# Will this change to a Trainium2 kernel pass its check?

The kernel runs 3 model parts in a row (gemma1b, dsv2, olmo1) on the 8 cores of one Trainium2 chip. It is written with Tile and Bass and kept as a source tree under src/, which a build step joins into one file. The check builds it, runs it in the instruction-level simulator with the race detector on, and compares the outputs with a reference. The source before the change passes.

## The change

~~~diff
--- a/src/dsv2/layer.py
+++ b/src/dsv2/layer.py
@@ -7,39 +7,27 @@
     loads = {name: (w, rows(env, name)) for w, name in ((m.wkv, "w_kv"), (m.wq, "w_q"), (m.lift, "w_lift"))}
     loads["w_o"] = pieces(m.wo, rows(env, "w_o"), (1,))
     return loads
-def fold(nc, s, m, c, w, k, freed, pool=False):
+def fold(nc, s, m, c, w, k, freed):
     g = lambda k: gain(c, "dsv2_g_a")[:, k : k + 1]
     if k + G < TILES:
         term = m.wtmp[:, k % 2, : w.shape[2]]
-        line, engine = (s.pool, nc.gpsimd) if pool else (s.act, nc.scalar)
         if k - 2 in freed:
-            engine.wait_ge(s.dve.sem, freed[k - 2])
-        if pool:
-            made = line.up(nc.gpsimd.tensor_scalar(term, w[:, k + G, :], g(k + G), None, ALU.mult))
-        else:
-            made = line.up(nc.scalar.activation(term, w[:, k + G, :], ACT.Copy, scale=g(k + G)))
-        nc.vector.wait_ge(line.sem, made)
+            nc.scalar.wait_ge(s.dve.sem, freed[k - 2])
+        nc.vector.wait_ge(s.act.sem, s.act.up(nc.scalar.activation(term, w[:, k + G, :], ACT.Copy, scale=g(k + G))))
         freed[k] = s.dve.up(nc.vector.scalar_tensor_tensor(w[:, k, :], w[:, k, :], g(k), term, ALU.mult, ALU.add))
     else:
         freed[k] = s.dve.up(nc.vector.tensor_scalar(w[:, k, :], w[:, k, :], g(k), None, ALU.mult))
-def fold_kv(env, m, tiles):
-    freed = {}
-    return (m.wkv, m.wtmp, env.c.gain), lambda s, i: [fold(env.nc, s, m, env.c, m.wkv, k, freed) for k in tiles(i)]
-def fold_q(env, m, tiles):
-    freed, nc = {}, env.nc
-    def work(s, i):
-        ks = tiles(i)
-        for k in ks:
-            fold(nc, s, m, env.c, m.wq, k, freed, pool=k % 2)
-        part = slice(ks[0], ks[-1] + 1)
-        nc.gpsimd.wait_ge(s.dve.sem, freed[ks[-1]])
-        q = m.wq[:, part, :].rearrange("p k (h e) -> p k h e", h=2)[:, :, :, 128:192]
-        s.pool.up(nc.gpsimd.tensor_copy(m.wqr[:, part, :].rearrange("p k (h e) -> p k h e", h=2), q))
-    return (m.wq, m.wqr, m.wtmp, env.c.gain), work
-def pack_kv(env, m):
+def folding(env, m, q, kv):
+    work = lambda w, tiles, freed: lambda s, i: [fold(env.nc, s, m, env.c, w, k, freed) for k in tiles(i)]
+    return (m.wq, m.wkv, m.wtmp, env.c.gain), work(m.wq, q, {}), work(m.wkv, kv, {})
+def pack(env, m):
+    nc = env.nc
     with env.lanes.section("dsv2.pack", [m.wkv, m.wkr]) as s:
         kv = m.wkv[:, :G, 512:576].unsqueeze(2).to_broadcast([128, G, 2, 64])
-        s.pool.up(env.nc.gpsimd.tensor_copy(m.wkr[:].rearrange("p k (r e) -> p k r e", r=2), kv))
+        s.pool.up(nc.gpsimd.tensor_copy(m.wkr[:].rearrange("p k (r e) -> p k r e", r=2), kv))
+    with env.lanes.section("dsv2.pack", [m.wq, m.wqr]) as s:
+        q = m.wq[:, :G, :].rearrange("p k (h e) -> p k h e", h=2)[:, :, :, 128:192]
+        s.pool.up(nc.gpsimd.tensor_copy(m.wqr[:].rearrange("p k (h e) -> p k h e", h=2), q))
 def lift_loads(env, m):
     out = []
     for name, tensors in (("w_gate", (m.gate0, m.gate1)), ("w_up", (m.up0, m.up1))):
--- a/src/dsv2/queries.py
+++ b/src/dsv2/queries.py
@@ -1,12 +1,12 @@
 from src.common import norms
 from src.common.consts import ACT, ALU
 from src.dsv2.config import FOLDED, GEMMA_TILES as G, SCALE, TILES
-ORDER = ((0, 1, 2), (2, 0, 1))
+ORDER = (2, 0, 1)
 def products(env, m, half):
     nc, b = env.nc, env.banks
     y = (m.yall0, m.yall1)[half]
     with env.lanes.section("dsv2.queries", [y, m.wq, m.wqr, *b[:3]]) as s:
-        for n in ORDER[half]:
+        for n in ORDER:
             for j in range(y.shape[2]):
                 k = FOLDED * half + j
                 w = m.wqr[:, k, :] if n == 2 else m.wq[:, k, 192 * n : 192 * n + 128]
--- a/src/gemma1b/ffn.py
+++ b/src/gemma1b/ffn.py
@@ -25,14 +25,14 @@
     with env.lanes.section("gemma.ffn", uses) as s:
         s.warm()
         moving = lambda k: m.hall0[:, :, k, :] if k < SPLIT else m.hall1[:, :, k - SPLIT, :]
-        ready = _lift(nc, s, m, b[0:6], TILES_ROWS, m.hida, moving, 8 * FIRST, SPLIT)
+        ready = _lift(nc, s, m, b[0:6], TILES_ROWS, m.hida, moving, 8 * FIRST, SPLIT, lambda i: other[1](s, i))
         s.release(m.hall0, m.hall1, m.gate, m.up0, m.up1, m.act, *b[:3])
         out = ffn.in_halves(SPLIT, m.parta0, m.parta1)
-        _lower(nc, s, m, b[3:7], range(TILES), m.hida, out, ready, 8 * FIRST, (SPLIT, m.parta0, m.parta1), lambda i: other[1](s, i))
-def lift_piece(env, m, first, last, banks=(0, 1, 2), other=((), None)):
+        _lower(nc, s, m, b[3:7], range(TILES), m.hida, out, ready, 8 * FIRST, (SPLIT, m.parta0, m.parta1), lambda i: other[2](s, i))
+def lift_piece(env, m, first, last, banks=(0, 1, 2)):
     nc, lanes, b = env.nc, env.lanes, [env.banks[i] for i in banks]
-    with lanes.section("gemma.lift", [m.hallc, m.gate, m.up0, m.up1, m.act, m.hidb, *b[: min(3, last - first)], *other[0]]) as s:
-        _lift(nc, s, m, b[0:3], TILES_ROWS[first:last], m.hidb, lambda k: m.hallc[:, :, k, :], 8 * (OWN - FIRST), between=other[1] and (lambda i: other[1](s, i)))
+    with lanes.section("gemma.lift", [m.hallc, m.gate, m.up0, m.up1, m.act, m.hidb, *b[: min(3, last - first)]]) as s:
+        _lift(nc, s, m, b[0:3], TILES_ROWS[first:last], m.hidb, lambda k: m.hallc[:, :, k, :], 8 * (OWN - FIRST))
 def lower_piece(env, m, first, last):
     nc, lanes, b = env.nc, env.lanes, env.banks
     with lanes.section("gemma.lower", [m.hidb, (m.down0, m.down1)[first // SPLIT], (m.down0, m.down1)[(last - 1) // SPLIT], m.partb, *b[3 : 3 + min(3, last - first)]]) as s:
--- a/src/schedule.py
+++ b/src/schedule.py
@@ -90,10 +90,11 @@
     stream.gate()
     down0, down1 = g_layer.lower_loads(env, g)
     more = d_layer.attention_loads(env, d)
-    stream.run((down0, [more["w_kv"]], down1, [more["w_q"]], [more["w_lift"]]))
+    stream.run(([more["w_q"]], down0, [more["w_kv"]], down1, [more["w_lift"]]))
     d_ffn.prepare(env, d.gate0, d.gate1, d.up0)
     d_keys.prepare(env, d)
-    g_ffn.first(env, g, d_layer.fold_kv(env, d, lambda i: [i] if i < 5 else range(5, 9) if i == 8 else []))
+    q, kv = {3: (0, 1), 4: (2, 3), 5: (4, 5), 6: (6, 7, 8)}, {4: (0,), 5: (1,), 6: (2,), 7: (3,), 8: range(4, 9)}
+    g_ffn.first(env, g, d_layer.folding(env, d, lambda i: q.get(i, ()), lambda i: kv.get(i, ())))
 def dsv2_attention(env, d, g, o):
     nc, tc, stream = env.nc, env.tc, env.stream
     lifts = d_layer.lift_loads(env, d)
@@ -104,7 +105,7 @@
         stream.gate()
         more = d_layer.attention_loads(env, d)
         stream.batch(lifts[0])
-        d_layer.pack_kv(env, d)
+        d_layer.pack(env, d)
         g_ffn.lift_piece(env, g, 0, 4)
         nc.scalar.preload_act_table_set(LOG_EXP)
         g_fold.run(env, g, False, d.y0a)
@@ -116,10 +117,11 @@
         stream.gate()
         stream.run((more["w_o"], *([load] for load in lifts[1:3])))
         nc.scalar.preload_act_table_set(GELU)
-        g_ffn.lift_piece(env, g, 4, 7, (3, 4, 0), d_layer.fold_q(env, d, lambda i: ((0, 1, 2), (3, 4, 5), (6, 7, 8))[i]))
+        g_ffn.lift_piece(env, g, 4, 7, banks=(3, 4, 0))
         d_ffn.prepare(env, d.up1)
         d_ffn.prepare_lower(env, d)
-        stream.batch(lifts[3])
+        k = o_layer.loads(env, o)["k"]
+        stream.run(([lifts[3]], k[:1], k[1:2], k[2:3], k[3:]))
         nc.scalar.preload_act_table_set(LOG_EXP)
         d_queries.squares(env, d)
         d_queries.products(env, d, 0)
@@ -142,6 +144,8 @@
         r.gather(3, d.h2a[:])
         g_ffn.lower_piece(env, g, 0, 9)
         d_attn_out.run(env, d, True)
+        stream.gate()
+        stream.batch(*d_layer.lower_loads(env, d)[0])
         r.gather(4, d.h2b[:])
         r.scatter(5, g.partb[:])
         stream.arrival(env.lanes, d.hall2b, g.arrived)
@@ -149,14 +153,13 @@
 def dsv2_ffn(env, d, o):
     stream = env.stream
     stream.gate()
-    stream.run(d_layer.lower_loads(env, d))
     more = o_layer.loads(env, o)
-    for loads in (more["k"][:2], more["k"][2:], more["qkv"][:1], more["qkv"][1:], more["v"], more["wo"]):
-        stream.batch(*loads)
+    stream.run((d_layer.lower_loads(env, d)[1], more["qkv"][:1], more["qkv"][1:], more["v"], more["wo"]))
     d_ffn.lift(env, d)
+    o_cache.run(env, o, 0)
+    o_cache.run(env, o, 1, banks=(3, 4, 7))
     d_ffn.pack_more(env, d)
-    d_ffn.lift_piece(env, d, 0, 2)
-    d_ffn.lift_piece(env, d, 2, 4)
+    d_ffn.lift_piece(env, d, 0, 1)
     d_ffn.lower(env, d)
 def tail(env, g, d, o, outs):
     nc, tc = env.nc, env.tc
@@ -164,22 +167,23 @@
     into = [d.sumsa[:], o.hall[:], o.mixall[:], d.sumsb0[:], d.sumsb1[:], o.res[:], y0[:], y1[0][:], y1[1][:], o.rows[:]]
     with Round(tc, into) as r:
         r.scatter(0, d.parta[:])
-        d_ffn.lift_piece(env, d, 4, 6)
+        d_ffn.lift_piece(env, d, 1, 3)
         nc.scalar.preload_act_table_set(LOG_EXP)
         g_fold.start(env, g, True)
         d_fold.first(env, d)
-        o_cache.run(env, o, 0)
+        o_cache.run(env, o, 2)
         o_entry.start(env, o, d.y1t)
-        o_cache.run(env, o, 1, banks=(3, 4, 5))
+        o_cache.run(env, o, 3, banks=(3, 4, 5))
         o_entry.finish(env, o)
         r.gather(1, o.h[:])
         r.scatter(5, d.y1t[:, :, 0:6].rearrange("p (s n) t -> p s n t", s=8))
-        o_cache.run(env, o, 2)
         g_fold.finish(env, g, True, env.c.y0t)
-        o_cache.run(env, o, 3, banks=(3, 4, 5))
+        nc.scalar.preload_act_table_set(SILU)
+        d_ffn.lift_piece(env, d, 3, 6)
         g_output.rows(env, g)
         g_output.own(env, g, y0)
         r.to_rank0(6, g.nat[:48, :], g_output.place(y0))
+        nc.scalar.preload_act_table_set(LOG_EXP)
         d_ffn.lower_piece(env, d, 0, 8)
         r.scatter(3, d.partb0[:])
         on_rank0(tc, lambda: g_output.store(env, y0, outs[0]))
~~~

## Review

The change moves folding into the first Gemma feed-forward section and moves several loads. Which files make up src/, and where are the layout and stream sources?

~~~text
$ wc -l src/*
     1 src/NAME
   206 src/build.py
    22 src/common/arena.py
    37 src/common/consts.py
    11 src/common/env.py
    40 src/common/exchange.py
    75 src/common/ffn.py
    17 src/common/leave.py
    17 src/common/norms.py
    43 src/common/order.py
   123 src/common/setup.py
    25 src/common/softmax.py
    47 src/common/stream.py
    14 src/common/tables.py
    32 src/dsv2/attn_out.py
     9 src/dsv2/config.py
    74 src/dsv2/ffn.py
    16 src/dsv2/fold.py
    37 src/dsv2/keys.py
    37 src/dsv2/latent.py
    54 src/dsv2/layer.py
    51 src/dsv2/mix.py
    13 src/dsv2/output.py
    72 src/dsv2/plan.py
    46 src/dsv2/queries.py
    22 src/dsv2/scores.py
    45 src/gemma1b/attn_out.py
    11 src/gemma1b/config.py
    51 src/gemma1b/entry.py
    39 src/gemma1b/ffn.py
    36 src/gemma1b/fold.py
    29 src/gemma1b/heads.py
    40 src/gemma1b/keys.py
    18 src/gemma1b/layer.py
    24 src/gemma1b/mix.py
    16 src/gemma1b/output.py
    68 src/gemma1b/plan.py
    27 src/gemma1b/queries.py
    30 src/gemma1b/scores.py
    17 src/main.py
    23 src/olmo1/cache.py
     9 src/olmo1/config.py
    26 src/olmo1/entry.py
    11 src/olmo1/layer.py
    22 src/olmo1/mix.py
    25 src/olmo1/output.py
    35 src/olmo1/plan.py
    41 src/olmo1/scores.py
    29 src/olmo1/token.py
   203 src/schedule.py
  2016 total
~~~

The list of files named src/dsv2/plan.py with 72 lines as a likely place of the tiles the change touches. Where are the DeepSeek tiles wq, wkv, wtmp, wqr and the lower weights placed?

~~~text
$ cat -n src/dsv2/plan.py | sed -n '1,72p'
1	from src.common.arena import BF16, CONST, F32, WEIGHT as W, WORK as A
2	TABLE = {
3	    "wkv": (W + 69312, [128, 16, 576], BF16),
4	    "wq": (W + 87744, [128, 16, 384], BF16),
5	    "wqr": (W + 100032, [128, 9, 128], BF16),
6	    "lift": (W + 104128, [128, 4, 512], BF16),
7	    "wo": (W + 108224, [128, 2, 2048], BF16),
8	    "gate0": (W + 116480, [128, 5568], BF16),
9	    "gate1": (W + 127616, [128, 5568], BF16),
10	    "up0": (W, [128, 5568], BF16),
11	    "up1": (W + 11136, [128, 5568], BF16),
12	    "down0": (W + 22272, [128, 6, 1024], BF16),
13	    "down1": (W + 34560, [128, 6, 1024], BF16),
14	    "wkr": (A + 25152, [128, 9, 128], BF16),
15	    "wtmp": (A + 39712, [128, 2, 576], F32),
16	    "y0a": (CONST + 5536, [128, 9, 32], BF16),
17	    "yall0": (W + 138752, [128, 8, 5, 32], BF16),
18	    "yall1": (W + 141312, [128, 8, 4, 32], BF16),
19	    "sqall": (W + 143360, [128, 9, 256], BF16),
20	    "rsq": (A + 53952, [128, 2], F32),
21	    "xga": (A + 13280, [128, 16, 6], F32),
22	    "xgb": (A + 13664, [128, 16, 26], F32),
23	    "sq": (A + 15328, [128, 9, 32], BF16),
24	    "sqa": (A + 15328, [128, 16, 6], BF16),
25	    "sqb": (A + 15520, [128, 16, 26], BF16),
26	    "lv": (A + 13280, [128, 4, 256], BF16),
27	    "rs": (A + 17376, [128, 32], F32),
28	    "lat": (A + 17504, [128, 5, 32], BF16),
29	    "latg": (A + 17824, [128, 4, 32], F32),
30	    "lsq": (A + 18336, [128, 4, 32], BF16),
31	    "lrs": (A + 18592, [128, 32], F32),
32	    "mixa": (A + 18720, [128, 2, 48], BF16),
33	    "mixb": (A + 18912, [128, 2, 208], BF16),
34	    "latall": (A + 29920, [128, 8, 5, 32], BF16),
35	    "q": (A + 32480, [128, 3, 256], BF16),
36	    "kn": (A + 34016, [128, 2, 256], BF16),
37	    "kr": (A + 16352, [128, 2, 256], BF16),
38	    "v": (A + 36064, [128, 2, 256], BF16),
39	    "t": (A + 47008, [128, 2, 256], F32),
40	    "kt": (A + 20736, [128, 2, 256], F32),
41	    "sm": (W + 146944, [128, 4, 256], F32),
42	    "st": (A + 53888, [128, 16], F32),
43	    "p": (W + 138752, [128, 4, 256], BF16),
44	    "inv": (W + 140800, [128, 2, 256], F32),
45	    "pt": (W + 144896, [128, 2, 2, 256], BF16),
46	    "partx": (A + 37088, [128, 8, 16, 6], BF16),
47	    "part0": (A + 38624, [128, 8, 8, 26], BF16),
48	    "part1": (A + 41952, [128, 8, 8, 26], BF16),
49	    "sumsx": (A + 22848, [128, 8, 16, 6], BF16),
50	    "sums0": (A + 24384, [128, 8, 8, 26], BF16),
51	    "sums1": (A + 27712, [128, 8, 8, 26], BF16),
52	    "x1": (A + 32480, [128, 16, 32], F32),
53	    "h2a": (A + 16352, [128, 16, 6], BF16),
54	    "h2b": (A + 16544, [128, 16, 26], BF16),
55	    "hall2a": (A + 3328, [128, 8, 16, 6], BF16),
56	    "hall2b": (A + 4864, [128, 8, 16, 26], BF16),
57	    "ha": (A + 17504, [128, 16, 48], BF16),
58	    "hb0": (A + 37088, [128, 8, 208], BF16),
59	    "hb1": (A + 40416, [128, 8, 208], BF16),
60	    "act": (A + 34560, [128, 3, 208], F32),
61	    "hida": (A + 19744, [128, 6, 48], BF16),
62	    "hidb": (A, [128, 6, 208], BF16),
63	    "parta": (A + 23232, [128, 8, 16, 6], BF16),
64	    "sumsa": (A + 24768, [128, 8, 16, 6], BF16),
65	    "partb0": (A + 37920, [128, 8, 8, 26], BF16),
66	    "partb1": (A + 41248, [128, 8, 8, 26], BF16),
67	    "sumsb0": (A + 44576, [128, 8, 8, 26], BF16),
68	    "sumsb1": (A + 47904, [128, 8, 8, 26], BF16),
69	    "y1t": (A + 51232, [128, 16, 32], BF16),
70	    "nat0": (A + 23232, [128, 1024], BF16),
71	    "nat1": (A + 20736, [128, 1024], BF16),
72	}
~~~

src/dsv2/plan.py lines 3 to 15 showed wkv at WEIGHT+69312, wq at WEIGHT+87744, wqr at WEIGHT+100032 and wtmp at WORK+39712. Open hazards: wtmp shared by two folds, Activation order, OLMo k loaded in an earlier phase. OLMo k is now loaded during the DeepSeek attention. Where does src/olmo1/plan.py place k and the other OLMo tiles?

~~~text
$ cat -n src/olmo1/plan.py | sed -n '1,35p'
1	from src.common.arena import BF16, F32, WEIGHT as W, WORK as A
2	TABLE = {
3	    **{f"k{i}": (W + 71424 + 6144 * i, [128, 24, 128], BF16) for i in range(4)},
4	    "v": (W + 46848, [128, 96, 128], BF16),
5	    "wq": (W + 96000, [128, 16, 256], BF16),
6	    "wk": (W + 104192, [128, 16, 256], BF16),
7	    "wv": (W + 138752, [128, 16, 256], BF16),
8	    "wo0": (W + 112384, [128, 8, 256], BF16),
9	    "wo1": (W + 146944, [128, 8, 256], BF16),
10	    "mean": (A + 3264, [128, 6], F32),
11	    "cen": (A + 2496, [128, 16, 6], F32),
12	    "cg": (A + 2880, [128, 16, 6], F32),
13	    "sq": (A + 20320, [128, 16, 6], BF16),
14	    "rs": (A + 20704, [128, 8], F32),
15	    "h": (A + 20512, [128, 16, 6], BF16),
16	    "hall": (A + 13280, [128, 8, 16, 6], BF16),
17	    "qk": (A + 14816, [128, 192], BF16),
18	    "turned": (A + 15200, [128, 192], F32),
19	    "qr": (A + 15968, [128, 192], BF16),
20	    "vt": (A + 16352, [128, 96], F32),
21	    "prod": (A + 16736, [128, 96], F32),
22	    "s": (A + 17120, [128, 96], F32),
23	    "st": (A + 17504, [128, 16], F32),
24	    "p": (A + 17568, [128, 128], BF16),
25	    "inv": (A + 17824, [128, 96], F32),
26	    "pt": (A + 18336, [128, 96], BF16),
27	    "new": (A + 18528, [128, 128], F32),
28	    "t": (A + 19040, [128, 96], F32),
29	    "mix": (A + 19424, [128, 2, 48], BF16),
30	    "mixall": (A + 52256, [128, 8, 2, 48], BF16),
31	    "res": (A + 30400, [128, 8, 2, 6], BF16),
32	    "yt": (A + 30592, [128, 96], BF16),
33	    "rows": (A + 7424, [128, 1792], BF16),
34	    "y": (A + 31296, [128, 256], BF16),
35	}
~~~

The DeepSeek plan gave the offsets, and the change swaps calls of stream.batch for stream.run and adds one gate. What do gate, run, batch and arrival in src/common/stream.py wait on?

~~~text
$ cat -n src/common/stream.py | sed -n '1,47p'
1	class Stream:
2	    DEPTH = 8
3	    def __init__(self, tc):
4	        self.tc, self.turn = tc, 0
5	        self.sems = [tc.alloc_semaphore(f"stream{i}") for i in range(self.DEPTH)]
6	        self.lines = {name: tc.alloc_semaphore(name) for name in ("pace", "left")}
7	        self.counts, self.last, self.need = dict.fromkeys(self.lines, 0), "pace", None
8	    def tick(self):
9	        self._tick(self.tc.nc.tensor, "pace")
10	    def _tick(self, engine, name):
11	        engine.nop().then_inc(self.lines[name], 1)
12	        self.counts[name] += 1
13	        self.last = name
14	    def sent(self, lanes, pause=()):
15	        with lanes.section("sent", list(pause[:1])) as s:
16	            s.pool.up(self.tc.nc.gpsimd.nop())
17	            for t in pause:
18	                self.tc.nc.gpsimd.wait_ge(s.pool.sem, s.pool.n)
19	                s.pool.up(self.tc.nc.gpsimd.memset(t[:], 0.0))
20	            self._tick(self.tc.nc.gpsimd, "left")
21	    def arrival(self, lanes, tensor, scratch):
22	        with lanes.section("arrival", [tensor, scratch]) as s:
23	            got = s.pool.up(self.tc.nc.gpsimd.tensor_copy(scratch[0:1, 0:1], tensor[0:1, 0, 0, 0:1]))
24	            self.tc.nc.gpsimd.wait_ge(s.pool.sem, got)
25	            self._tick(self.tc.nc.gpsimd, "left")
26	    def gate(self, ahead=False):
27	        name = "pace" if ahead else self.last
28	        self.need = self.lines[name], self.counts[name] + ahead
29	    def batch(self, *loads, queue=None):
30	        queue = queue or self.tc.nc.sync
31	        sem = self.sems[self.turn % self.DEPTH]
32	        loads = list(loads)
33	        tensors = list({id(load[0]): load[0] for load in loads}.values())
34	        with self.tc.tile_critical(name=f"load{self.turn}", done={(sem, 16 * len(loads)): [t[:] for t in tensors]}):
35	            if self.need:
36	                queue.wait_ge(*self.need)
37	                self.need = None
38	            for tensor, source, *dst in loads:
39	                queue.dma_start(dst[0] if dst else tensor[:], source).then_inc(sem, 16)
40	        self.turn += 1
41	    def run(self, batches):
42	        for loads in batches:
43	            self.batch(*loads)
44	def pieces(tensor, source, cuts, dst=None):
45	    dst = tensor[:] if dst is None else dst
46	    edges = [0, *cuts, source.shape[1]]
47	    return [(tensor, source[:, a:z, :], dst[:, a:z, :]) for a, z in zip(edges, edges[1:])]
~~~

The change passes folding callbacks to two helper calls, _lift and _lower, in src/gemma1b/ffn.py, at parameters whose meaning is not visible in the change. Where do _lift and _lower pass those callbacks on?

~~~text
$ cat -n src/gemma1b/ffn.py | sed -n '1,39p'
1	from src.common import ffn
2	from src.common.consts import ACT
3	from src.gemma1b.config import FIRST, HIDDEN_TILES, LATE, OWN, SPLIT, TILES
4	TILES_ROWS = [(i, rows) for i, (_, rows) in enumerate(HIDDEN_TILES)]
5	AT = [at for at, _ in HIDDEN_TILES]
6	ROWS = [rows for _, rows in HIDDEN_TILES]
7	def _lift(nc, s, m, banks, tiles, hid, moving, columns, split=0, between=None):
8	    return ffn.lift(
9	        nc, s, banks, tiles, TILES,
10	        lambda i, k: m.gate[:, k, AT[i] : AT[i] + ROWS[i]],
11	        lambda i, k: m.up0[:, k, AT[i] : AT[i] + ROWS[i]] if k < LATE else m.up1[:, k - LATE, AT[i] : AT[i] + ROWS[i]],
12	        moving,
13	        ACT.Gelu_apprx_tanh, lambda i: m.act[:, i, :], lambda i: hid[: ROWS[i], i, :], columns, split, between=between,
14	    )
15	def _lower(nc, s, m, banks, outs, hid, out, ready, columns, halves=None, between=None):
16	    down = lambda n, k: m.down0[: ROWS[k], k, 128 * n : 128 * n + 128] if n < SPLIT else m.down1[: ROWS[k], k, 128 * (n - SPLIT) : 128 * (n - SPLIT) + 128]
17	    ffn.lower(
18	        nc, s, banks, outs, len(ROWS), down,
19	        lambda k: hid[: ROWS[k], k, :], ready,
20	        out, columns, lambda bank: bank.rearrange("p (c t) -> p c t", c=8), halves, between,
21	    )
22	def first(env, m, other):
23	    nc, b = env.nc, env.banks
24	    uses = [m.hall0, m.hall1, m.gate, m.up0, m.up1, m.down0, m.down1, m.act, m.hida, m.parta0, m.parta1, *b[:7], *other[0]]
25	    with env.lanes.section("gemma.ffn", uses) as s:
26	        s.warm()
27	        moving = lambda k: m.hall0[:, :, k, :] if k < SPLIT else m.hall1[:, :, k - SPLIT, :]
28	        ready = _lift(nc, s, m, b[0:6], TILES_ROWS, m.hida, moving, 8 * FIRST, SPLIT)
29	        s.release(m.hall0, m.hall1, m.gate, m.up0, m.up1, m.act, *b[:3])
30	        out = ffn.in_halves(SPLIT, m.parta0, m.parta1)
31	        _lower(nc, s, m, b[3:7], range(TILES), m.hida, out, ready, 8 * FIRST, (SPLIT, m.parta0, m.parta1), lambda i: other[1](s, i))
32	def lift_piece(env, m, first, last, banks=(0, 1, 2), other=((), None)):
33	    nc, lanes, b = env.nc, env.lanes, [env.banks[i] for i in banks]
34	    with lanes.section("gemma.lift", [m.hallc, m.gate, m.up0, m.up1, m.act, m.hidb, *b[: min(3, last - first)], *other[0]]) as s:
35	        _lift(nc, s, m, b[0:3], TILES_ROWS[first:last], m.hidb, lambda k: m.hallc[:, :, k, :], 8 * (OWN - FIRST), between=other[1] and (lambda i: other[1](s, i)))
36	def lower_piece(env, m, first, last):
37	    nc, lanes, b = env.nc, env.lanes, env.banks
38	    with lanes.section("gemma.lower", [m.hidb, (m.down0, m.down1)[first // SPLIT], (m.down0, m.down1)[(last - 1) // SPLIT], m.partb, *b[3 : 3 + min(3, last - first)]]) as s:
39	        _lower(nc, s, m, b[3:6], range(first, last), m.hidb, lambda n: m.partb[:, :, n, :], (), 8 * (OWN - FIRST))
~~~

The change to src/gemma1b/ffn.py hands its callbacks on to helper functions, and src/common/ffn.py holds 75 lines of shared code. Which waits and counts do the shared lift and lower loops use?

~~~text
$ cat -n src/common/ffn.py | sed -n '1,75p'
1	from src.common.consts import ALU
2	def lift(nc, s, banks, tiles, depth, gate, up, moving, act_fn, act, hidden, columns, split=0, tick=None, between=None):
3	    pe, sc, dve = s.pe, s.act, s.dve
4	    ring, counts, fulls = 3 if split else len(banks), [], {}
5	    def products(bank, at, w, m, ks):
6	        for k in ks:
7	            last = nc.tensor.matmul(bank[: w(m, k).shape[-1], at : at + columns], w(m, k), moving(k), start=k == 0, stop=k == depth - 1)
8	        return last
9	    if split:
10	        for ks in (range(split), range(split, depth)):
11	            for i, (m, _) in enumerate(tiles[:ring]):
12	                products(banks[2 * i], 0, gate, m, ks)
13	                last = products(banks[2 * i + 1], 0, up, m, ks)
14	                if ks[-1] == depth - 1:
15	                    fulls[i] = pe.up(last)
16	                elif i == 0 and tick:
17	                    tick()
18	    for i, (m, rows) in enumerate(tiles):
19	        wide = split and i < ring
20	        bank, second = (banks[2 * i], banks[2 * i + 1]) if wide else (banks[i % ring],) * 2
21	        at = 0 if wide else 256
22	        if not wide:
23	            if i >= ring:
24	                nc.tensor.wait_ge(dve.sem, counts[i - ring])
25	            products(bank, 0, gate, m, range(depth))
26	            fulls[i] = pe.up(products(bank, 256, up, m, range(depth)))
27	        if between:
28	            between(i)
29	        nc.scalar.wait_ge(pe.sem, fulls[i])
30	        if i >= ring:
31	            nc.scalar.wait_ge(dve.sem, counts[i - ring])
32	        lit = sc.up(nc.scalar.activation(act(i % ring)[:rows, :columns], bank[:rows, :columns], act_fn))
33	        nc.vector.wait_ge(sc.sem, lit)
34	        counts.append(dve.up(nc.vector.tensor_tensor(hidden(m), act(i % ring)[:rows, :columns], second[:rows, at : at + columns], ALU.mult)))
35	    return counts
36	def lower(nc, s, banks, outs, depth, down, hidden, ready, out, columns, view, halves=None, between=None):
37	    pe, sc, dve = s.pe, s.act, s.dve
38	    ring, freed, last_of = len(banks), [], {}
39	    def product(i, n, k):
40	        return nc.tensor.matmul(banks[i % ring][:, :columns], down(n, k), hidden(k), start=k == 0, stop=k == depth - 1)
41	    early = outs[: ring - 1] if ready else ()
42	    for i, n in enumerate(early):
43	        for k in range(depth - 1):
44	            if i == 0:
45	                nc.tensor.wait_ge(dve.sem, ready[min(max(k, 2), depth - 2)])
46	            product(i, n, k)
47	    for i, n in enumerate(outs):
48	        if i >= ring:
49	            line, count = freed[i - ring]
50	            nc.tensor.wait_ge(line.sem, count)
51	        if i == 0 and ready:
52	            nc.tensor.wait_ge(dve.sem, ready[depth - 1])
53	        for k in range(depth - 1 if i < len(early) else 0, depth):
54	            last = product(i, n, k)
55	        full, bank = pe.up(last), banks[i % ring]
56	        if i % 2:
57	            nc.vector.wait_ge(pe.sem, full)
58	            freed.append((dve, dve.up(nc.vector.tensor_copy(out(n), view(bank[:, :columns])))))
59	        else:
60	            nc.scalar.wait_ge(pe.sem, full)
61	            freed.append((sc, sc.up(nc.scalar.copy(out(n), view(bank[:, :columns])))))
62	        last_of[freed[-1][0]] = freed[-1][1]
63	        if halves and n in (halves[0] - 1, outs[-1]):
64	            for line, count in last_of.items():
65	                s.free(line, count, halves[1] if n < halves[0] else halves[2])
66	        if between:
67	            between(i)
68	def in_halves(split, first, second):
69	    return lambda n: first[:, :, n, :] if n < split else second[:, :, n - split, :]
70	def fold(nc, pe, ident, into, parts, tick=None):
71	    for r in range(8):
72	        last = nc.tensor.matmul(into, ident[:, :], parts(r), start=r == 0, stop=r == 7)
73	        if tick and r == 0:
74	            tick()
75	    return pe.up(last)
~~~

In src/common/ffn.py lines 42 to 60, PE waits for the DVE hidden counts and Activation waits for PE. src/olmo1/plan.py line 3 puts k2 and k3 at WEIGHT+83712 to 96000, partly inside wq, and src/schedule.py calls products later. Does src/common/arena.py give these tables the same bytes?

~~~text
$ cat -n src/common/arena.py | sed -n '1,22p'
1	from types import SimpleNamespace
2	from concourse import mybir
3	BF16, F32 = mybir.dt.bfloat16, mybir.dt.float32
4	CONST, WORK, WEIGHT, END = 0, 7616, 61696, 212800
5	class Arena:
6	    def __init__(self, nc, stack):
7	        self.nc = nc
8	        self.base = -(-nc.sbuf_base // 64) * 64
9	        self.slab = stack.enter_context(nc.sbuf_tensor("arena", [128, END // 4], F32, align_bytes=64))
10	        assert nc.sbuf_base - self.base >= END, (nc.sbuf_base, self.base)
11	        self.banks = [stack.enter_context(nc.psum_tensor(f"bank{i}", [128, 512], F32)) for i in range(8)]
12	    def lay(self, prefix, table):
13	        out = {}
14	        for name, (at, shape, dtype) in table.items():
15	            size = 2 if dtype == BF16 else 4
16	            for n in shape[1:]:
17	                size *= n
18	            assert at % 32 == 0 and at + size <= END, (prefix, name, at, size)
19	            out[name] = self.nc.alloc_sbuf_tensor_at(f"{prefix}_{name}", shape, dtype, offset=self.base + at)
20	        return SimpleNamespace(**out)
21	def half(bank):
22	    return bank[:, :].bitcast(BF16)
~~~

src/common/arena.py line 19 places tiles as raw bytes in one slab, so k2 and k3 do share bytes with wq. The change to src/dsv2/queries.py leaves wq and wqr in the section of products. Which bytes of wq does it read?

~~~text
$ cat -n src/dsv2/queries.py | sed -n '1,46p'
1	from src.common import norms
2	from src.common.consts import ACT, ALU
3	from src.dsv2.config import FOLDED, GEMMA_TILES as G, SCALE, TILES
4	ORDER = ((0, 1, 2), (2, 0, 1))
5	def products(env, m, half):
6	    nc, b = env.nc, env.banks
7	    y = (m.yall0, m.yall1)[half]
8	    with env.lanes.section("dsv2.queries", [y, m.wq, m.wqr, *b[:3]]) as s:
9	        for n in ORDER[half]:
10	            for j in range(y.shape[2]):
11	                k = FOLDED * half + j
12	                w = m.wqr[:, k, :] if n == 2 else m.wq[:, k, 192 * n : 192 * n + 128]
13	                last = nc.tensor.matmul(b[n][:, :256], w, y[:, :, j, :], start=k == 0, stop=k == G - 1)
14	        s.pe.up(last)
15	def squares(env, m):
16	    with env.lanes.section("dsv2.squares", [m.yall0, m.yall1, m.sqall]) as s:
17	        for y, tiles in ((m.yall0, slice(0, FOLDED)), (m.yall1, slice(FOLDED, G))):
18	            s.act.up(norms.squares(env.nc, m.sqall[:, tiles, :].rearrange("p k (c j) -> p c k j", c=8), y[:]))
19	def _roots(env, s, m, bank):
20	    nc, c = env.nc, env.c
21	    for q in range(2):
22	        for k in range(G):
23	            twice = k + G < TILES
24	            last = nc.tensor.matmul(bank[:, q : q + 1], m.sqall[:, k, 128 * q : 128 * q + 128], c.weights2[:, twice : twice + 1], start=k == 0, stop=k == G - 1)
25	    return s.pe.up(last)
26	def turn(env, m):
27	    nc, c, b = env.nc, env.c, env.banks
28	    uses = [m.q, m.t, m.sqall, m.rsq, c.turn32, c.cos2, c.sin2, c.weights2, c.eps, *b[:4], b[7]]
29	    with env.lanes.section("dsv2.turn", uses) as s:
30	        pe, act, dve, pool = s.pe, s.act, s.dve, s.pool
31	        wide, order = (lambda ap: ap.rearrange("p (c j) -> p c j", c=8)), (lambda ap: ap.rearrange("p (j c) -> p c j", c=8))
32	        got = act.up(nc.scalar.activation(m.q[:, 2, :], b[2][:, :256], ACT.Copy, scale=SCALE))
33	        sums = _roots(env, s, m, b[7])
34	        nc.tensor.wait_ge(act.sem, got)
35	        swapped = pe.up(nc.tensor.matmul(b[3][:, :256], c.turn32[:, :], m.q[:, 2, :], start=True, stop=True))
36	        nc.gpsimd.wait_ge(act.sem, got)
37	        with_cos = pool.up(nc.gpsimd.tensor_tensor(wide(m.t[:, 0, :]), wide(m.q[:, 2, :]), order(c.cos2[:]), ALU.mult))
38	        nc.vector.wait_ge(pe.sem, swapped)
39	        t = dve.up(nc.vector.tensor_tensor(wide(m.t[:, 1, :]), wide(b[3][:, :256]), order(c.sin2[:]), ALU.mult))
40	        for n in (0, 1):
41	            act.up(nc.scalar.activation(m.q[:, n, :], b[n][:, :256], ACT.Copy, scale=SCALE))
42	        root = norms.root(nc, s, m.rsq[:], b[7][:, 0:2], c.eps[:, 4:5], (pe, sums), scale=1.0 / 2048)
43	        nc.vector.wait_ge(dve.sem, t)
44	        nc.vector.wait_ge(pool.sem, with_cos)
45	        dve.up(nc.vector.tensor_tensor(m.q[:, 2, :], m.t[:, 0, :], m.t[:, 1, :], ALU.add))
46	        s.free(act, root, m.rsq)
~~~

src/dsv2/queries.py line 12 reads wq rows k below 9 at 192n to 192n+128. The source shows tile_critical in the load batches. Which pages of docs describe tile_critical and its rules on order and on reused memory?

~~~text
$ grep -rnE 'tile_critical|manual_schedule' docs
(library or docs, not printed)
~~~

docs/trainium-docs/programming-models/02-tile.md lines 118 to 176 cover sections. How does done treat overlapping tiles, reused semaphores and waits?

~~~text
$ cat -n docs/trainium-docs/programming-models/02-tile.md | sed -n '116,186p'
(library or docs, not printed)
~~~

For sections with done=, 02-tile.md counts two tensors as aliases if alloc_sbuf_tensor_at put them on common bytes under different names: except between instructions of the same body, Tile orders their accesses as it would overlapping ones to a single tensor. With done=, an increment of a listed semaphore, unless it comes from another core, waits for the full count of the section before it. Where do the library sources deal with a read through one tensor of bytes another tensor has written?

~~~text
$ grep -rnE 'now another|another tensor|stale read|uninitiali[sz]ed read|overlapp?ing tensor|alloc_sbuf_tensor_at' lib/concourse
(library or docs, not printed)
~~~

The grep over lib/concourse pointed to lib/concourse/bass_interp_rust.pyi line 462. What does that line make of a read of bytes that another tensor wrote?

~~~text
$ cat -n lib/concourse/bass_interp_rust.pyi | sed -n '445,485p'
(library or docs, not printed)
~~~

lib/concourse/bass_interp_rust.pyi lines 461 to 463 say that a read of bytes last written through another tensor raises by default. The overlap of k2 and k3 with wq remains. Does the changed kernel stop at the read of wq in products?

## Verdict

1. The change folds wq inside gemma.ffn, packs wqr afterwards, and loads OLMo k0 to k3 behind lifts[3], before d_queries.products.
2. Before, k was loaded in dsv2_ffn (src/schedule.py 153-155), after products.
3. wtmp is shared by two folds with separate freed records. PE waits for the DVE count ready[6] (src/common/ffn.py 51-52), Activation waits for PE (60), and the kv fold follows from i=4, so the q reads are finished. This hazard is closed.
4. With done=, this core's increment of a stream semaphore used again waits for the full count of the section before it (02-tile.md), here a count of DMA completions. Each k load, in a section with done=, also starts only once earlier code has finished with the tensors the load accesses (02-tile.md). No cycle was found here.
5. Tail overlaps were not all worked through.
6. Decisive: k2 covers WEIGHT+83712 to 89856 and k3 89856 to 96000 (24*128*2 = 6144 bytes each). wq starts at 87744, with 768 bytes per row, so rows 0 to 8 end at 94656. Products reads these rows for n=0 and n=1. wq and the k tiles are placed by alloc_sbuf_tensor_at under different names, so at the edges of a section with done= Tile orders their accesses as it would overlapping ones to a single tensor (02-tile.md): the matmuls wait for the k loads and then read key bytes through wq. By default such a read, of bytes that another tensor wrote last, raises (bass_interp_rust.pyi). wqr at 100032 is intact, so n=2 likely passes and n=0 fails.

Forecast: bad read.

## The check

~~~text
tile_stack_gemma1b_dsv2_olmo1.py: 48 modules, 1851 lines
E   concourse.bass_interp.WorkerFailure: Worker process crashed during simulation: 1 (exit code 1), 2 (exit code 1), 3 (exit code 1), 5 (exit code 1), 6 (exit code 1), 7 (exit code 1), 8 (exit code 1)
E   Worker 1 raised RuntimeError: Attempt to read data for sbuf tensor timed_kernel/dsv2_wq_177 (id: 90) accessed memory that's potentially conflicting with
E     - timed_kernel/olmo_k2_247 (debug: Some(OpDebugInfo(OpDebugInfoData { op_name: None, tensorizer_id: None, filename: Some("tile_stack_gemma1b_dsv2_olmo1.py"), lineno: Some(22), bass_funcname: Some("common_arena__Arena.lay"), kernel_name: Some("test_tile_stack_gemma1b_dsv2_olmo1:timed_kernel"), 
E    [len(self.mem_ids) = 205]
E   caused by RuntimeError: in instruction I-1677: OpDebugInfo(OpDebugInfoData { op_name: None, tensorizer_id: None, filename: Some("tile_stack_gemma1b_dsv2_olmo1.py"), lineno: Some(753), bass_funcname: Some("dsv2_queries__products"), kernel_name: Some("test_tile_stack_gemma1b_dsv2_olmo1:timed_kernel"), 
E   (The other workers' errors are in this exception's `raised`, and on stderr.)
1 failed
~~~

## Finding the cause

The output answers yes: worker 1 raised in products because its read of dsv2_wq met bytes of olmo_k2. Which lines of the changed src/schedule.py issue the k loads, and where do the two products calls stand after them?

~~~text
$ cat -n src/schedule.py | sed -n '97,168p'
97	    g_ffn.first(env, g, d_layer.folding(env, d, lambda i: q.get(i, ()), lambda i: kv.get(i, ())))
98	def dsv2_attention(env, d, g, o):
99	    nc, tc, stream = env.nc, env.tc, env.stream
100	    lifts = d_layer.lift_loads(env, d)
101	    with Round(tc, [g.sumsa0[:], g.sumsa1[:], d.yall0[:], d.yall1[:], d.latall[:]]) as r:
102	        r.scatter(0, g.parta0[:])
103	        r.scatter(1, g.parta1[:])
104	        stream.sent(env.lanes)
105	        stream.gate()
106	        more = d_layer.attention_loads(env, d)
107	        stream.batch(lifts[0])
108	        d_layer.pack(env, d)
109	        g_ffn.lift_piece(env, g, 0, 4)
110	        nc.scalar.preload_act_table_set(LOG_EXP)
111	        g_fold.run(env, g, False, d.y0a)
112	        r.gather(2, d.y0a[:, :FOLDED, :])
113	        r.gather(3, d.y0a[:, FOLDED:, :])
114	        d_latent.run(env, d)
115	        r.gather(4, d.lat[:])
116	        stream.sent(env.lanes, [g.pause])
117	        stream.gate()
118	        stream.run((more["w_o"], *([load] for load in lifts[1:3])))
119	        nc.scalar.preload_act_table_set(GELU)
120	        g_ffn.lift_piece(env, g, 4, 7, banks=(3, 4, 0))
121	        d_ffn.prepare(env, d.up1)
122	        d_ffn.prepare_lower(env, d)
123	        k = o_layer.loads(env, o)["k"]
124	        stream.run(([lifts[3]], k[:1], k[1:2], k[2:3], k[3:]))
125	        nc.scalar.preload_act_table_set(LOG_EXP)
126	        d_queries.squares(env, d)
127	        d_queries.products(env, d, 0)
128	        d_keys.rotary(env, d)
129	        d_queries.products(env, d, 1)
130	        d_queries.turn(env, d)
131	        d_keys.run(env, d)
132	    env.nc.gpsimd.tensor_copy(env.c.y0t[:, :, :OWN], d.y0a[:])
133	    d_scores.run(env, d)
134	def dsv2_out(env, d, g, o):
135	    stream = env.stream
136	    with Round(env.tc, [d.sumsx[:], d.sums0[:], d.sums1[:], d.hall2a[:], d.hall2b[:], g.sumsb[:]]) as r:
137	        d_mix.start(env, d)
138	        r.scatter(0, d.partx[:])
139	        d_mix.products(env, d, 0)
140	        r.scatter(1, d.part0[:])
141	        d_mix.products(env, d, 1)
142	        r.scatter(2, d.part1[:])
143	        d_attn_out.run(env, d, False)
144	        r.gather(3, d.h2a[:])
145	        g_ffn.lower_piece(env, g, 0, 9)
146	        d_attn_out.run(env, d, True)
147	        stream.gate()
148	        stream.batch(*d_layer.lower_loads(env, d)[0])
149	        r.gather(4, d.h2b[:])
150	        r.scatter(5, g.partb[:])
151	        stream.arrival(env.lanes, d.hall2b, g.arrived)
152	        env.nc.scalar.preload_act_table_set(SILU)
153	def dsv2_ffn(env, d, o):
154	    stream = env.stream
155	    stream.gate()
156	    more = o_layer.loads(env, o)
157	    stream.run((d_layer.lower_loads(env, d)[1], more["qkv"][:1], more["qkv"][1:], more["v"], more["wo"]))
158	    d_ffn.lift(env, d)
159	    o_cache.run(env, o, 0)
160	    o_cache.run(env, o, 1, banks=(3, 4, 7))
161	    d_ffn.pack_more(env, d)
162	    d_ffn.lift_piece(env, d, 0, 1)
163	    d_ffn.lower(env, d)
164	def tail(env, g, d, o, outs):
165	    nc, tc = env.nc, env.tc
166	    y0, y1 = g_output.buffer(env), d_output.buffers(env)
167	    into = [d.sumsa[:], o.hall[:], o.mixall[:], d.sumsb0[:], d.sumsb1[:], o.res[:], y0[:], y1[0][:], y1[1][:], o.rows[:]]
168	    with Round(tc, into) as r:
~~~

The output names instruction I-1677 in dsv2_queries__products on worker 1, and workers 2, 3, 5, 6, 7 and 8 crashed as well. Does check.log name a tile other than wq or k2 in the errors of any worker?

~~~text
$ grep -rnE 'Attempt to read|potentially|uninitialized|RaceCondition|SemaphoreRace|olmo_k' check.log
33:RuntimeError: Attempt to read data for sbuf tensor timed_kernel/dsv2_wq_177 (id: 90) accessed memory that's potentially conflicting with
53:RuntimeError: Attempt to read data for sbuf tensor timed_kernel/dsv2_wq_177 (id: 90) accessed memory that's potentially conflicting with
73:RuntimeError: Attempt to read data for sbuf tensor timed_kernel/dsv2_wq_177 (id: 90) accessed memory that's potentially conflicting with
93:RuntimeError: Attempt to read data for sbuf tensor timed_kernel/dsv2_wq_177 (id: 90) accessed memory that's potentially conflicting with
113:RuntimeError: Attempt to read data for sbuf tensor timed_kernel/dsv2_wq_177 (id: 90) accessed memory that's potentially conflicting with
133:RuntimeError: Attempt to read data for sbuf tensor timed_kernel/dsv2_wq_177 (id: 90) accessed memory that's potentially conflicting with
153:RuntimeError: Attempt to read data for sbuf tensor timed_kernel/dsv2_wq_177 (id: 90) accessed memory that's potentially conflicting with
170:E   Worker 1 raised RuntimeError: Attempt to read data for sbuf tensor timed_kernel/dsv2_wq_177 (id: 90) accessed memory that's potentially conflicting with
171:E     - timed_kernel/olmo_k2_247 (debug: Some(OpDebugInfo(OpDebugInfoData { op_name: None, tensorizer_id: None, filename: Some("tile_stack_gemma1b_dsv2_olmo1.py"), lineno: Some(22), bass_funcname: Some("common_arena__Arena.lay"), kernel_name: Some("test_tile_stack_gemma1b_dsv2_olm
~~~

src/schedule.py calls rotary between the two products calls, and k0 and k1 would stay ahead of it. Do the key sections in src/dsv2/keys.py read wkv or any other tile in the bytes of k0 and k1?

~~~text
$ cat -n src/dsv2/keys.py | sed -n '1,37p'
1	from src.common.consts import ALU
2	from src.dsv2.config import LATENT_TILES as L
3	def rotary(env, m):
4	    nc, c, b = env.nc, env.c, env.banks
5	    with env.lanes.section("dsv2.rotary", [m.latall, m.lv, m.kr, m.kt, c.turn32, c.cos2, c.sin2, b[4]]) as s:
6	        pe, dve, pool = s.pe, s.dve, s.pool
7	        raw = m.latall[:, :, L, :]
8	        swapped = pe.up(nc.tensor.matmul(b[4][:, :256], c.turn32[:, :], raw, start=True, stop=True))
9	        wide, order = (lambda ap: ap.rearrange("p (c j) -> p c j", c=8)), (lambda ap: ap.rearrange("p (j c) -> p c j", c=8))
10	        with_cos = pool.up(nc.gpsimd.tensor_tensor(wide(m.kt[:, 0, :]), raw, order(c.cos2[:]), ALU.mult))
11	        s.free(pool, pool.up(nc.gpsimd.tensor_copy(m.lv[:].rearrange("p k (c j) -> p c k j", c=8), m.latall[:, :, :L, :])), m.lv)
12	        nc.vector.wait_ge(pe.sem, swapped)
13	        t = dve.up(nc.vector.tensor_tensor(wide(m.kt[:, 1, :]), wide(b[4][:, :256]), order(c.sin2[:]), ALU.mult))
14	        nc.vector.wait_ge(dve.sem, t)
15	        nc.vector.wait_ge(pool.sem, with_cos)
16	        for h in range(2):
17	            rows = slice(64 * h, 64 * h + 64)
18	            dve.up(nc.vector.tensor_tensor(m.kr[rows, h, :], m.kt[rows, 0, :], m.kt[rows, 1, :], ALU.add))
19	def prepare(env, m):
20	    env.nc.gpsimd.memset(m.kr[:], 0.0)
21	def run(env, m):
22	    nc, b = env.nc, [env.banks[i] for i in (5, 6, 7, 4)]
23	    with env.lanes.section("dsv2.keys", [m.latall, m.lv, m.lift, m.kn, m.v, *b]) as s:
24	        pe, act = s.pe, s.act
25	        for h in range(2):
26	            for k in range(L):
27	                last = nc.tensor.matmul(b[h][:, :256], m.lift[:, k, 256 * h : 256 * h + 128], m.latall[:, :, k, :], start=k == 0, stop=k == L - 1)
28	            full = pe.up(last)
29	            nc.scalar.wait_ge(pe.sem, full)
30	            act.up(nc.scalar.copy(m.kn[:, h, :], b[h][:, :256]))
31	        for i in range(2):
32	            for k in range(L):
33	                w = m.lift[:, k, :].rearrange("p (h e) -> p h e", h=2)[:, :, 128:256]
34	                last = nc.tensor.matmul(b[2 + i][:, :256], m.lv[:, k, 128 * i : 128 * i + 128], w, start=k == 0, stop=k == L - 1)
35	            full = pe.up(last)
36	            nc.scalar.wait_ge(pe.sem, full)
37	            act.up(nc.scalar.copy(m.v[:, i, :], b[2 + i][:, :256]))
~~~

src/dsv2/keys.py lines 5 and 23 list no wkv, so rotary and run do not need the bytes of k0 and k1, and the listing of check.log shows wq in each of its eight error lines and k2 once, under worker 1's error. Moving k2 and k3 behind the second products call of src/schedule.py leaves k0 and k1 early. Does the kernel pass with this order?

The message names a read of dsv2_wq over bytes last written through olmo_k2, in products. The changed line 124 of src/schedule.py issues k2 and k3 before products (lines 127 and 129). k2 lies at WEIGHT+83712 to 89856 and k3 at 89856 to 96000, while products reads wq rows 0 to 8, at 87744 to 94656. The loads come behind the fold and the pack and overwrite wq, and the matmuls for n=0 then find k2 bytes. k0 and k1 end at 83712, inside wkv, which latent (line 114) has read before. The cure is to issue k2 and k3 after the second products call.

~~~diff
--- a/src/schedule.py
+++ b/src/schedule.py
@@ -121,12 +121,13 @@
         d_ffn.prepare(env, d.up1)
         d_ffn.prepare_lower(env, d)
         k = o_layer.loads(env, o)["k"]
-        stream.run(([lifts[3]], k[:1], k[1:2], k[2:3], k[3:]))
+        stream.run(([lifts[3]], k[:1], k[1:2]))
         nc.scalar.preload_act_table_set(LOG_EXP)
         d_queries.squares(env, d)
         d_queries.products(env, d, 0)
         d_keys.rotary(env, d)
         d_queries.products(env, d, 1)
+        stream.run((k[2:3], k[3:]))
         d_queries.turn(env, d)
         d_keys.run(env, d)
     env.nc.gpsimd.tensor_copy(env.c.y0t[:, :, :OWN], d.y0a[:])
~~~

The kernel likely passes. k2 and k3 then wait for the matmuls of both products calls, which read wq before the loads write, and k0 and k1 stay early. The overlaps of the tail that were not worked through remain the main risk.

~~~text
tile_stack_gemma1b_dsv2_olmo1.py: 48 modules, 1852 lines
Relative error of output 0 in the simulator: 4.981e-03
Relative error of output 1 in the simulator: 6.575e-03
Relative error of output 2 in the simulator: 7.441e-03
1 passed
~~~

The fix was run again with one part left out at a time (lines of the changed kernel):
- src/schedule.py:124: needed; without it: E   concourse.bass_interp.WorkerFailure: Worker process crashed during simulation: 2 (exit code 1), 6 (exit code 1)
- src/schedule.py:130: needed; without it: E   AssertionError: relative error 1.600338e-01 > 2e-2 in output 2

## Why

In the changed `src/schedule.py`, line 124 issued the loads of OLMo k2 and k3 before `d_queries.products` at lines 127 and 129. The plans put k2 at WEIGHT+83712 to 89856 and k3 at 89856 to 96000, while products reads from wq rows 0 to 8, at 87744 to 94656. Worker 1 stopped in products: its read of `dsv2_wq` met bytes last written through `olmo_k2`. With both loads behind the second products call, and k0 and k1 left early, the kernel passed. The runs do not isolate k3: the error names k2, and both loads moved together.

To carry away: in these runs the kernel failed where k2 and k3 were loaded ahead of the products calls that read wq on shared bytes, and passed where both loads came only after those calls.

Read before the verdict: src/dsv2/plan.py:1-72, src/olmo1/plan.py:1-35, src/common/stream.py:1-47, src/gemma1b/ffn.py:1-39, src/common/ffn.py:1-75, src/common/arena.py:1-22, src/dsv2/queries.py:1-46, docs/trainium-docs/programming-models/02-tile.md:116-186, lib/concourse/bass_interp_rust.pyi:445-485.
